# Will this change to a Trainium2 kernel pass its check?

The kernel runs 3 model parts in a row (qwen306, citri, f5) on the 8 cores of one Trainium2 chip. It is written with Tile and Bass and kept as a source tree under src/, which a build step joins into one file. The check builds it, runs it in the instruction-level simulator with the race detector on, and compares the outputs with a reference. The source before the change passes.

## The change

~~~diff
--- a/src/citri/config.py
+++ b/src/citri/config.py
@@ -8,6 +8,6 @@
 POSITIONS = 640
 EPS = 1e-6
 AHEAD = (3, 7)
-WARM = {"halo": 7, "gelu": 8, "pool": (2, 4), "gate": (5, 6)}
+WARM = {"halo": 7, "gelu": 8, "pool": (2, 4), "gate": (0, 6)}
 EDGE = 52
 
--- a/src/citri/plan.py
+++ b/src/citri/plan.py
@@ -24,8 +24,8 @@
     "g16": (20928, [P, 6], BF16),
     "cx0": (51648, [P, 3, 88], BF16),
     "cx1": (52192, [P, 3, 88], BF16),
-    "cy0": (52736, [P, 3, 88], BF16),
-    "cy1": (22880, [P, 3, 88], BF16),
+    "cy0": (53760, [P, 3, 88], BF16),
+    "cy1": (54304, [P, 3, 88], BF16),
     "part": (20992, [P, 6], F32),
     "parts": (21024, [P, 8, 6], F32),
     "pool": (21216, [P, 6], F32),
--- a/src/schedule.py
+++ b/src/schedule.py
@@ -50,23 +50,23 @@
         halo.gather(k, x, 2)
 def citri(k):
     t, f = k.t, k.f
-    with exchange(k, t["parts"][:]) as x:
+    mod = (f["mod"][:].rearrange("p (r f) -> p r f", r=8), f["modS"][:], "R p f -> S p R f")
+    with exchange(k, t["parts"][:], mod[0], sems=2) as x:
         block(k, 0)
         sums(k, x)
+        x.all_gather(mod, sem=1)
     gate(k, 0, "fup3")
-    mod = (f["mod"][:].rearrange("p (r f) -> p r f", r=8), f["modS"][:], "R p f -> S p R f")
     entry = [(f["hA"][:].rearrange("p r k t -> p r (k t)"), f["hS"][:].rearrange("p k t -> p (k t)"), "R p f -> S p R f"), (f["rsA"][:], f["rsS"][:], "R p f -> S p R f")]
     y0 = qwen_output.rows(k, 64, 128)
-    with exchange(k, t["parts"][:], *(out for out, _, _ in (mod, *entry)), *(out[:, 1:] for out, _ in y0), sems=5) as x:
-        x.all_gather(mod, sem=1)
+    with exchange(k, t["parts"][:], *(out for out, _, _ in entry), *(out[:, 1:] for out, _ in y0), sems=4) as x:
         block(k, 1)
         sums(k, x)
-        x.to_zero(y0, sem=4)
+        x.to_zero(y0, sem=3)
         gate(k, 1, None, lambda s: setup.prepare(k, s), lambda s, i, ready: setup.mean(k, s, i, ready))
         f5_attention.centre(k)
-        x.gather_each(entry[0], sem=2)
+        x.gather_each(entry[0], sem=1)
         f5_attention.norm(k)
-        x.gather_each(entry[1], sem=3, wait=True)
+        x.gather_each(entry[1], sem=2, wait=True)
         citri_output.own_rows(k)
 def f5(k):
     f, rows = k.f, (citri_output.rows(k), qwen_output.rows(k, 0, 64))
~~~

## Review

Nothing has been printed yet beyond the change itself, which moves the mod all-gather, moves cy0 and cy1, and alters WARM gate. Which files make up src/, so that the definitions behind exchange, WARM and the plan can be found?

~~~text
$ wc -l src/*
     1 src/NAME
   206 src/build.py
    12 src/citri/config.py
    81 src/citri/gate.py
    43 src/citri/halo.py
   196 src/citri/mix.py
    28 src/citri/output.py
    57 src/citri/plan.py
    29 src/common/arena.py
    85 src/common/attend.py
    67 src/common/consts.py
    57 src/common/exchange.py
    20 src/common/kit.py
    17 src/common/mm.py
    36 src/common/norm.py
    45 src/common/order.py
    13 src/common/softmax.py
    48 src/common/stream.py
     6 src/common/warm.py
   176 src/f5/attention.py
    11 src/f5/config.py
   147 src/f5/mlp.py
     7 src/f5/output.py
    62 src/f5/plan.py
    92 src/f5/setup.py
    12 src/main.py
    54 src/qwen306/attention.py
    12 src/qwen306/config.py
   132 src/qwen306/mlp.py
    61 src/qwen306/oproj.py
    14 src/qwen306/output.py
    63 src/qwen306/plan.py
   161 src/qwen306/qkv.py
    34 src/qwen306/start.py
    86 src/schedule.py
  2171 total
~~~

The list shows src/common/exchange.py with 57 lines, and the change passes a different sems count and a mod output to exchange. What does exchange do at entry, at exit and for each gather?

~~~text
$ cat -n src/common/exchange.py | sed -n '1,57p'
1	from contextlib import contextmanager
2	from concourse import mybir
3	from concourse.replica_groups import CoreAddress, get_dma_mask_from_physical, logical_to_physical_core_id
4	ALL = [list(range(8))]
5	@contextmanager
6	def exchange(k, *outs, stream=None, sems=1):
7	    with k.tc.collective(replica_groups=ALL, shared_outs=list(outs), sems=sems, stream=stream, alternate_barrier_sems=True) as cc:
8	        yield Group(k, cc)
9	class Group:
10	    def __init__(self, k, cc):
11	        self.k, self.cc = k, cc
12	    def all_to_all(self, pairs, pattern, sem=0):
13	        inc = sum(self.cc.remote_dma_broadcast_einops(out, src, remote_sem=self.cc.sems[sem], rearrange=pattern) for out, src in pairs)
14	        self.cc.wait_inc(self.cc.sems[sem], inc, acquire=[out for out, _ in pairs])
15	    def all_gather(self, *moves, sem=0):
16	        inc = sum(self.cc.remote_dma_broadcast_einops(out, src, remote_sem=self.cc.sems[sem], repeat=pattern) for out, src, pattern in moves)
17	        self.cc.wait_inc(self.cc.sems[sem], inc, acquire=[out for out, _, _ in moves])
18	    def gather_each(self, *moves, sem=0, wait=False):
19	        for got, (out, src, pattern) in zip(self.cc.sems[sem:], moves):
20	            inc = self.cc.remote_dma_broadcast_einops(out, src, remote_sem=got, repeat=pattern)
21	            self.cc.wait_inc(got, inc, acquire=[out], block_collective=wait and out is moves[-1][0])
22	    def arms(self):
23	        for arm in self.k.tc.SwitchCoreId([mybir.EngineType.Pool]):
24	            rank, me = arm.logical % 8, arm.pa.phys
25	            def route(to, frm=me, arm=arm, rank=rank):
26	                phys = logical_to_physical_core_id(arm.logical - rank + to, arm.node_id_4)
27	                at = CoreAddress.from_physical(phys)
28	                return dict(pid=at.pnc, routing_id=at.rid, dma_engine_mask=get_dma_mask_from_physical(frm, phys))
29	            yield arm, rank, route
30	    def to_partner(self, *moves):
31	        for _, rank, route in self.arms():
32	            way = route(rank ^ 1)
33	            for sem, (out, src) in zip(self.cc.sems, moves):
34	                self.cc.remote_dma(out, src, remote_sem=sem, **way)
35	            got = way["dma_engine_mask"].bit_count()
36	        for sem, (out, _) in zip(self.cc.sems, moves):
37	            self.cc.wait_inc(sem, got, acquire=[out])
38	    def enter_zero(self, *outs):
39	        for _, rank, _ in self.arms():
40	            if not rank:
41	                self.cc.wait_entry_barrier(synchronizes=list(outs))
42	    def to_zero(self, *moves, sem=0, after=None, entered=False):
43	        for arm, rank, route in self.arms():
44	            if not rank and not entered:
45	                self.cc.wait_entry_barrier(synchronizes=[out[:, 1:] for move in moves for out, _ in move])
46	            for got, move in zip(self.cc.sems[sem:], moves):
47	                if rank:
48	                    way = route(0)
49	                    sent = {} if after is None else dict(local_sem=self.cc.sems[after])
50	                    for out, src in move:
51	                        self.cc.remote_dma(out[:, rank], src, remote_sem=got, **way, **sent)
52	                    if sent:
53	                        self.cc.wait_inc(sent["local_sem"], len(move) * way["dma_engine_mask"].bit_count(), acquire_for_writing=[src for _, src in move], block_collective=True)
54	                else:
55	                    peers = [logical_to_physical_core_id(arm.logical + r, arm.node_id_4) for r in range(1, 8)]
56	                    inc = sum(route(0, frm=p)["dma_engine_mask"].bit_count() for p in peers)
57	                    self.cc.wait_inc(got, inc * len(move), acquire=[out[:, 1:] for out, _ in move])
~~~

The list shows src/citri/plan.py with 57 lines, and the change moves cy0 and cy1 in it. Which tiles have byte ranges that meet the new places of cy0 and cy1?

~~~text
$ cat -n src/citri/plan.py | sed -n '1,57p'
1	from src.citri.config import EDGE
2	from src.common.arena import BF16, F32, P, WORK
3	TABLE = {
4	    "dg0": (53760, [P, 30, 128], BF16),
5	    "dg1": (61440, [P, 30, 128], BF16),
6	    "xc0": (4096, [P, 6, 96], BF16),
7	    **{f"y16{g}": (5248 + 576 * g, [P, 3, 96], BF16) for g in range(2)},
8	    "eS": (6400, [P, 2, EDGE], BF16),
9	    "eA": (49152, [P, 12, 2, EDGE], BF16),
10	    "pre0": (8576, [P, 4, 92], F32),
11	    "cen": (10784, [P, 6, 92], F32),
12	    "sq": (35328, [P, 6, 128], BF16),
13	    "pre1": (14112, [P, 4, 92], F32),
14	    "bias": (15616, [P, 12], F32),
15	    "mean": (15680, [P, 92], F32),
16	    "rstd": (10048, [P, 92], F32),
17	    "h": (70080, [P, 6, 94], BF16),
18	    "hid": (71264, [P, 12, 94], BF16),
19	    "yb": (16384, [P, 6, 92], F32),
20	    "x1": (18592, [P, 6, 92], F32),
21	    "lsb": (16064, [P, 2, 6], F32),
22	    "sums": (20800, [P, 12, 2], F32),
23	    "g1": (20896, [P, 6], F32),
24	    "g16": (20928, [P, 6], BF16),
25	    "cx0": (51648, [P, 3, 88], BF16),
26	    "cx1": (52192, [P, 3, 88], BF16),
27	    "cy0": (52736, [P, 3, 88], BF16),
28	    "cy1": (22880, [P, 3, 88], BF16),
29	    "part": (20992, [P, 6], F32),
30	    "parts": (21024, [P, 8, 6], F32),
31	    "pool": (21216, [P, 6], F32),
32	    "pool16": (21248, [P, 6], BF16),
33	    "z16": (21280, [P, 1], BF16),
34	    "gate": (21312, [P, 6], F32),
35	    "lsh": (21344, [P, 2, 6], F32),
36	    "rs": (21408, [P, 1], F32),
37	    "diag": (21440, [P, 92], F32),
38	    "y1T": (21824, [P, 6, 88], BF16),
39	}
40	IN_RING = {"y1all": (33024, [P, 8, 768], BF16)}
41	ELSEWHERE = {"cup12": WORK + 36864, "cdown10": WORK + 43008}
42	def loads(ins):
43	    def cut(k):
44	        return lambda t: t[:, 0:3072].rearrange("p (k n) -> p k n", k=k)
45	    def rows(w):
46	        return w.rearrange("(k p) n -> p k n", p=P)
47	    out = []
48	    for b in (0, 1):
49	        for j in range(3):
50	            out.append((f"cup{b}{j}", 3072, [(cut(6), rows(ins[f"citri_w_up{b}"][:, 512 * j : 512 * (j + 1)]))]))
51	        for j in range(3):
52	            out.append((f"cdown{b}{j}", 3072, [(cut(4), rows(ins[f"citri_w_down{b}"][512 * j : 512 * (j + 1), :]))]))
53	        out.append((f"cse{b}", 1344, [
54	            (lambda t: t[:, 0:576].rearrange("p (k n) -> p k n", k=6), rows(ins[f"citri_w_sq{b}"])),
55	            (lambda t: t[0:96, 576:1344], ins[f"citri_w_ex{b}"][:, :]),
56	        ]))
57	    return out
~~~

The list shows src/citri/gate.py with 81 lines, and the change alters WARM gate from (5, 6) to (0, 6). What does gate do with the pooled sums and the warm counts?

~~~text
$ cat -n src/citri/gate.py | sed -n '1,80p'
1	from concourse import mybir
2	from src.citri.mix import conv, last_column, three
3	from src.common.mm import chain, cols
4	from src.common.order import Section
5	from src.common.warm import warm
6	from src.citri.config import AHEAD, COLS, CT, POSITIONS, WARM
7	ALU, ACT, AX = mybir.AluOpType, mybir.ActivationFunctionType, mybir.AxisListType
8	class Ahead:
9	    def __init__(self, k, s):
10	        self.k, self.s, self.acc, self.got = k, s, k.arena.bank(0)[:, 0 : COLS[1]], []
11	    def conv(self, g):
12	        k, s = self.k, self.s
13	        done = conv(k, s, 1, AHEAD[g], lambda i: k.t[f"y16{g}"][:, i % 3, :], g)
14	        s.act.need(done)
15	        self.got.append(s.act(k.nc.scalar.copy(k.t[f"cy{g}"][:], three(k.arena.bank(AHEAD[g]), COLS[1]))))
16	        s.ends_at(self.got[g], k.arena.psum[AHEAD[g] // 2])
17	        s.ends_at(done, k.t[f"y16{g}"])
18	        return done
19	    def mean(self):
20	        for name, first in (("cx", True), ("cy", False)):
21	            for i in range(CT):
22	                self.s.pe.need(None if first else self.got[i // 3])
23	                self.k.nc.tensor.matmul(self.acc, self.k.consts.ones[:], self.k.t[f"{name}{i // 3}"][:, i % 3, :], start=first and i == 0, stop=False)
24	    def gated(self, ready):
25	        s, t = self.s, self.k.t
26	        s.pe.need(ready)
27	        for i in range(CT):
28	            m = self.k.nc.tensor.matmul(self.acc, t["g16"][:, i : i + 1].to_broadcast([128, 128]), t[f"cy{i // 3}"][:, i % 3, :], start=False, stop=i == CT - 1)
29	        s.ends_at(s.pe(m), self.k.arena.psum[0], *(t[x] for x in ("cx0", "cx1", "cy0", "cy1", "g16", "dg1")), self.k.consts.ones)
30	def gate(k, b, fill, during=None, behind=None):
31	    nc, t, c, ar = k.nc, k.t, k.consts, k.arena
32	    n = COLS[b]
33	    with Section(k, f"citri_gate{b}") as s:
34	        if b:
35	            during(s)
36	            x, yb, rest = t["x1"][:, :, 2 : 2 + n], t["yb"][:, :, 0:n], t["cen"][:, :, 0:n]
37	            ready = s.dve(nc.vector.tensor_tensor(out=rest, in0=yb, in1=x, op=ALU.add))
38	        else:
39	            last_column(k, s, 1)
40	            ahead = Ahead(k, s)
41	            s.sp.need(ahead.conv(0))
42	            k.stream.pump(s, fill)
43	        warm(k, s, WARM["pool"][b], 6)
44	        total = m = s.dve(nc.vector.tensor_reduce(out=t["pool"][:], in_=t["parts"][:].rearrange("p r f -> p f r"), axis=AX.X, op=ALU.add))
45	        s.dve.need(m)
46	        m = s.dve(nc.vector.scalar_tensor_tensor(out=t["pool16"][:], in0=t["pool"][:], scalar=1.0 / POSITIONS, in1=c.span(f"b_down{b}"), op0=ALU.mult, op1=ALU.add))
47	        w, _ = k.stream.use(s, f"cse{b}")
48	        s.pe.need(m)
49	        z = ar.bank(4)[0:96, 16:17]
50	        s.dve.need(s.pe(chain(s, z, [(cols(w.t, i, 96), t["pool16"][:, i : i + 1]) for i in range(CT)])))
51	        m = s.dve(nc.vector.tensor_scalar(out=t["z16"][0:96, :], in0=z, scalar1=c.col(f"b_sq{b}")[0:96, :], scalar2=0.0, op0=ALU.add, op1=ALU.max))
52	        if b == 0:
53	            ahead.conv(1)
54	        s.pe.need(m)
55	        gate, at = ar.bank(4)[:, 24:30], c.where[f"b_ex{b}"][1]
56	        nc.tensor.matmul(gate, c.ident[:], c.cols16[:, at : at + CT], start=True, stop=False)
57	        for i in range(CT):
58	            m = nc.tensor.matmul(gate[:, i : i + 1], w.t[0:96, 576 + 128 * i : 704 + 128 * i], t["z16"][0:96, :], start=False, stop=i == CT - 1)
59	        last = s.pe(m)
60	        if b == 0:
61	            ahead.mean()
62	        warm(k, s, WARM["gate"][b], 6)
63	        s.act.need(last)
64	        ex = s.act(nc.scalar.activation(t["gate"][:], gate, ACT.Tanh, scale=0.5))
65	        s.dve.need(ex)
66	        if b:
67	            s.dve.need(ready)
68	            for i in range(CT):
69	                m = s.dve(nc.vector.scalar_tensor_tensor(out=t["y1T"][:, i, :], in0=yb[:, i, :], scalar=t["gate"][:, i : i + 1], in1=rest[:, i, :], op0=ALU.mult, op1=ALU.add))
70	                behind(s, i, m)
71	            s.ends_at(m, t["y1T"], t["x1"], t["yb"], t["cen"])
72	        else:
73	            m = s.dve(nc.vector.tensor_scalar(out=t["g1"][:], in0=t["gate"][:], scalar1=1.0, scalar2=None, op0=ALU.add))
74	            s.ends_at(m, t["g1"])
75	            s.act.need(ex)
76	            ahead.gated(s.act(nc.scalar.activation(t["g16"][:], t["gate"][:], ACT.Copy, scale=2.0**-10)))
77	        k.stream.free(s, f"cse{b}", last)
78	        s.ends_at(ex, ar.psum[2])
79	        s.ends_at(last, c.cols16, c.ident)
80	        s.ends_at(m, *(t[x] for x in ("pool", "pool16", "z16", "gate")), c.cols[1], c.cols[2])
~~~

The list shows src/citri/mix.py with 196 lines, likely the home of the block. Where do the block's tiles get written and read?

~~~text
$ cat -n src/citri/mix.py | sed -n '1,80p'
1	from concourse import mybir
2	from src.common.mm import blocks, chain, cols
3	from src.common.norm import rstd_diagonal, spread
4	from src.common.order import Section
5	from src.common.warm import warm
6	from src.citri.config import A_AT, AHEAD, B_AT, C, COLS, CT, EPS, HT, TAPS, WARM
7	from src.citri.halo import blank_outside, own_columns
8	from src.f5 import setup as f5
9	ALU, ACT, AX = mybir.AluOpType, mybir.ActivationFunctionType, mybir.AxisListType
10	BACK = 1024.0 / C
11	def diagonals(k, s, b, part):
12	    for i in range(10 * part, 10 * part + 10):
13	        m = s.dve(k.nc.vector.tensor_scalar(out=k.t[f"dg{b}"][:, i, :], in0=k.consts.ident[:], scalar1=k.consts.col(f"taps{b}", i), scalar2=None, op0=ALU.mult))
14	    s.ends_at(m, k.t[f"dg{b}"], k.consts.cols[1], k.consts.ident)
15	def sums(k, x):
16	    x.all_gather((k.t["parts"][:], k.t["part"][:], "R p f -> S p R f"))
17	def y_of(k, b, i):
18	    return cols(k.arena.bank(0), i, COLS[b]) if i < 3 else k.arena.bank((1, 5, 4)[i - 3])[:, 0 : COLS[b]]
19	def three(bank, n):
20	    return bank[:, 0 : 3 * n].rearrange("p (k n) -> p k n", k=3)
21	def conv(k, s, b, bank, x, g):
22	    n, dg = COLS[b], k.t[f"dg{b}"]
23	    for i in range(3 * g, 3 * g + 3):
24	        m = chain(s, cols(k.arena.bank(bank), i % 3, n), [(dg[:, j * CT + i, :], x(i)[:, j : j + n]) for j in range(TAPS)])
25	    return s.pe(m)
26	def layer_scale(k, s):
27	    nc, t, c = k.nc, k.t, k.consts
28	    for b in (0, 1):
29	        m = s.dve(nc.vector.tensor_scalar(out=t["lsh"][:, b, :], in0=c.span(f"ls{b}"), scalar1=0.5, scalar2=None, op0=ALU.mult))
30	    s.dve.need(m)
31	    for b in (0, 1):
32	        m = s.dve(nc.vector.tensor_tensor(out=t["lsb"][:, b, :], in0=t["lsh"][:, b, :], in1=c.span(f"b_down{b}"), op=ALU.mult))
33	    s.ends_at(m, t["lsh"], t["lsb"])
34	def last_column(k, s, b):
35	    n = COLS[b]
36	    m = s.dve(k.nc.vector.tensor_copy(k.t["h"][:, :, n : n + 1], k.consts.span(f"b_a{b}").unsqueeze(2)))
37	    s.ends_at(m, k.t["h"])
38	    return m
39	def centred(k, s):
40	    nc, t, c, ar, n = k.nc, k.t, k.consts, k.arena, COLS[0]
41	    xc, tap = t["xc0"], c.where["taps0"][1]
42	    own = own_columns(k, s)
43	    warm(k, s, WARM["halo"], 4)
44	    s.pe.need(own)
45	    wide = lambda i: c.cols16[:, tap + i : tap + i + 1].to_broadcast([128, 128])
46	    m = chain(s, ar.bank(2)[:, 0:n], [(wide(j * CT + i), xc[:, i, j : j + n]) for i in range(CT) for j in range(TAPS)])
47	    s.act.need(s.pe(m))
48	    m = s.act(nc.scalar.activation(t["mean"][:, 0:n], ar.bank(2)[:, 0:n], ACT.Copy, scale=-1.0 / C))
49	    s.dve.need(m)
50	    last_column(k, s, 0)
51	    for g in range(2):
52	        done = conv(k, s, 0, g, lambda i: xc[:, i, :], g)
53	        s.dve.need(done)
54	        cen = s.dve(nc.vector.tensor_tensor(out=t["cen"][:, 3 * g : 3 * g + 3, 0:n], in0=three(ar.bank(g), n), in1=t["mean"][:, 0:n].unsqueeze(1).to_broadcast([128, 3, n]), op=ALU.add))
55	        yield cen
56	    s.ends_at(done, t["dg0"], c.cols16)
57	    s.ends_at(cen, ar.psum[0], t["mean"])
58	def joined(k, s):
59	    nc, t, n = k.nc, k.t, COLS[1]
60	    for g in range(2):
61	        bank = three(k.arena.bank(AHEAD[g]), n)
62	        for i in range(3 * g, 3 * g + 3):
63	            m = s.dve(nc.vector.scalar_tensor_tensor(out=t["cen"][:, i, 0:n], in0=bank[:, i % 3, :], scalar=t["g1"][:, i : i + 1], in1=t[f"cx{g}"][:, i % 3, :], op0=ALU.mult, op1=ALU.add))
64	        cen = t["cen"][:, 3 * g : 3 * g + 3, 0:n]
65	        s.dve.need(m)
66	        m = s.dve(nc.vector.scalar_tensor_tensor(out=cen, in0=k.arena.bank(0)[:, 0:n].unsqueeze(1).to_broadcast([128, 3, n]), scalar=-BACK, in1=cen, op0=ALU.mult, op1=ALU.add))
67	        yield m
68	    s.ends_at(m, t["cx0"], t["cx1"], k.arena.psum[0])
69	def block(k, b):
70	    nc, t, c, ar = k.nc, k.t, k.consts, k.arena
71	    n = COLS[b]
72	    part = lambda name, g: t[name][:, 3 * g : 3 * g + 3, 0:n]
73	    with Section(k, f"citri_mix{b}") as s:
74	        if b == 0:
75	            layer_scale(k, s)
76	            cond = f5.silu_cond(k, s)
77	        sq, h = [], []
78	        gain = c.span(f"g_a{b}").unsqueeze(2)
79	        for g, cen in enumerate(joined(k, s) if b else centred(k, s)):
80	            s.act.need(cen)
~~~

mod and modS belong to the f5 table, and the change places mod's gather one exchange earlier. Which offsets do mod and modS have in src/f5/plan.py, and who shares them?

~~~text
$ cat -n src/f5/plan.py | sed -n '1,62p'
1	from src.common.arena import BF16, F32, P
2	from src.f5.config import PARTS, WIDE
3	KEPT = {
4	    "turn": (5504, [P, P], BF16),
5	    "cosT": (6144, [P, 512], BF16),
6	    "sinT": (7168, [P, 512], BF16),
7	}
8	TABLE = {
9	    "cnat": (74240, [P, 2, 4, 32], BF16),
10	    "c32": (66048, [32, 2, 512], BF16),
11	    "spread": (68096, [32, P], BF16),
12	    "th": (16128, [P, 8], F32),
13	    "sc16": (16160, [P, 8], BF16),
14	    "modS": (58944, [P, 6], F32),
15	    "mod": (58976, [P, 48], F32),
16	    "mod1": (59168, [P, 16], F32),
17	    "mb": (59232, [P, 16], F32),
18	    "bias": (59296, [P, 3], F32),
19	    "rs": (59328, [P, 1], F32),
20	    "sh16": (59360, [P, 8], BF16),
21	    "wt": (59392, [P, 384], F32),
22	    "xb": (0, [P, 8, 64], F32),
23	    "cen": (2048, [P, 8, 64], F32),
24	    "nrm": (4096, [P, 8, 64], F32),
25	    "sq": (6144, [P, 8, 64], BF16),
26	    "hS": (7168, [P, 6, 64], BF16),
27	    "rsS": (7936, [P, 64], F32),
28	    "rsA": (2048, [P, 8, 64], F32),
29	    "hA": (22880, [P, 8, 6, 64], BF16),
30	    "qn": (36864, [P, 3, 512], F32),
31	    "qb": (16384, [P, 3, 512], BF16),
32	    "t1": (59392, [P, 2, 512], BF16),
33	    "t2": (61440, [P, 2, 512], BF16),
34	    "qkT": (63488, [P, 2, 512], BF16),
35	    "V": (65536, [P, 4, 2, 66], BF16),
36	    "dg": (70912, [P, 64], F32),
37	    "row": (20480, [P, 2, 128], BF16),
38	    "mix": (20992, [P, 2, 128], BF16),
39	    "peak": (21504, [P, 8], BF16),
40	    "rinv": (21536, [P, 8], F32),
41	    "probT": (24576, [P, 2, 1024], BF16),
42	    "mS": (28800, [P, 8, 64], BF16),
43	    "mA": (29824, [P, 8, 64], BF16),
44	    "x2": (30848, [P, 8, 64], F32),
45	    "h2": (61440, [P, 8, 66], BF16),
46	    "bup": (60928, [P, 16], F32),
47	    "hid": (67840, [P, 16, 64], BF16),
48	    "y2T": (69888, [P, 8, 64], BF16),
49	    "x16": (71168, [P, 8, 64], BF16),
50	    **{f"y2all{i}": (36864 + 4096 * i, [64, 8, WIDE], BF16) for i in range(PARTS)},
51	}
52	def loads(ins):
53	    def cut(k, a=0, b=None):
54	        return lambda t: t[:].rearrange("p (k n) -> p k n", k=k)[:, :, a:b]
55	    def rows(w):
56	        return w.rearrange("(k p) n -> p k n", p=P)
57	    out = [(f"fmod{j}", 3072, [(cut(4), rows(ins["f5_w_mod"][512 * j : 512 * (j + 1), :]))]) for j in range(2)]
58	    out.append(("fqkv", 3072, [(cut(8, 128 * j, 128 * (j + 1)), rows(ins[f"f5_w_{n}"])) for j, n in enumerate("qkv")]))
59	    out += [(f"fwo{j}", 4096, [(cut(4), rows(ins["f5_w_o"][512 * j : 512 * (j + 1), :]))]) for j in range(2)]
60	    out += [(f"fup{j}", 4096, [(cut(8), rows(ins["f5_w_up"][:, 512 * j : 512 * (j + 1)]))]) for j in range(4)]
61	    out += [(f"fdown{j}", 4096, [(cut(4), rows(ins["f5_w_down"][512 * j : 512 * (j + 1), :]))]) for j in range(4)]
62	    return out
~~~

Block 0 calls silu_cond and gate 1 calls prepare and mean. Where in src/f5/setup.py is modS written and mod read?

~~~text
$ cat -n src/f5/setup.py | sed -n '1,80p'
1	from concourse import mybir
2	from src.common.mm import blocks, chain, cols, turn_blocks
3	from src.f5.config import GATE_A, GATE_M, KT, SCALE, SCALE_A, SCALE_M, SHIFT_A
4	ALU, ACT = mybir.AluOpType, mybir.ActivationFunctionType
5	def load(k, s):
6	    for j, n in enumerate(("f5_cos", "f5_sin")):
7	        m = s.dma(k.loads[2], k.f["cnat"][:, j], k.ins[n].rearrange("(i p) f -> p i f", p=128))
8	    s.ends_at(m, k.f["cnat"])
9	def tables(k, s):
10	    nc, f, ar = k.nc, k.f, k.arena
11	    a = s.pool(nc.gpsimd.memset(f["turn"][:], 0.0))
12	    b = s.pool(nc.gpsimd.memset(f["spread"][:], 0.0))
13	    s.pool.need(a, b)
14	    for odd, fill in ((1, 1.0), (0, -1.0)):
15	        half = f["turn"][:].rearrange("p (i e) -> p i e", e=2)[:, :, odd]
16	        turn = s.pool(nc.gpsimd.affine_select(out=half, in_=half, pattern=[[-2, 64]], compare_op=ALU.not_equal, fill=fill, base=odd - 1, channel_multiplier=1))
17	    wide = f["spread"][:].rearrange("p (h i e) -> p h i e", h=2, e=2)
18	    spread = s.pool(nc.gpsimd.affine_select(out=wide, in_=wide, pattern=[[0, 2], [-1, 32], [0, 2]], compare_op=ALU.not_equal, fill=1.0, base=0, channel_multiplier=1))
19	    s.dve.need(s.pe(turn_blocks(s, ar.bank16(7), [f["cnat"][:, j, i, :] for j in range(2) for i in range(4)])))
20	    m = s.dve(nc.vector.tensor_copy(f["c32"][:].rearrange("p j n -> p (j n)"), ar.bank16(7)[0:32, :]))
21	    for j, n in enumerate(("cosT", "sinT")):
22	        yield
23	        s.pe.need(m, spread)
24	        s.dve.need(s.pe(nc.tensor.matmul(ar.bank(7), f["spread"][:], f["c32"][:, j, :], start=True, stop=True)))
25	        m = s.dve(nc.vector.tensor_copy(f[n][:], ar.bank(7)))
26	    s.ends_at(turn, f["turn"])
27	    s.ends_at(m, f["spread"], f["cnat"], f["c32"], f["cosT"], f["sinT"], ar.psum[3])
28	def silu_cond(k, s):
29	    nc, f, cond = k.nc, k.f, k.consts.span("f5_cond")
30	    m = s.act(nc.scalar.activation(f["th"][:], cond, ACT.Tanh, scale=0.5))
31	    s.dve.need(m)
32	    m = s.dve(nc.vector.scalar_tensor_tensor(out=f["th"][:], in0=f["th"][:], scalar=1.0, in1=cond, op0=ALU.add, op1=ALU.mult))
33	    s.dve.need(m)
34	    m = s.dve(nc.vector.tensor_scalar(out=f["sc16"][:], in0=f["th"][:], scalar1=0.5, scalar2=None, op0=ALU.mult))
35	    s.ends_at(m, f["th"], f["sc16"], k.consts.cols[2])
36	    return m
37	def modulate(k, s, acc, ready):
38	    f = k.f
39	    s.pe.need(ready)
40	    w = [k.stream.use(s, f"fmod{j}") for j in range(2)]
41	    s.pe.need(*[loaded for _, loaded in w])
42	    for i in range(6):
43	        m = chain(s, acc[:, i : i + 1], [(cols(blocks(w[kk // 4][0].t, 4)[:, kk % 4, :], i), f["sc16"][:, kk : kk + 1]) for kk in range(KT)])
44	    last = s.pe(m)
45	    for j in range(2):
46	        k.stream.free(s, f"fmod{j}", last)
47	    s.ends_at(last, f["sc16"])
48	    return last
49	def keep(k, s, acc, done):
50	    s.dve.need(done)
51	    m = s.dve(k.nc.vector.tensor_tensor(out=k.f["modS"][:], in0=acc, in1=k.consts.span("f5_b_mod"), op=ALU.add))
52	    s.ends_at(m, k.f["modS"], k.consts.cols[2])
53	    return m
54	def derived(k, s):
55	    nc, f, c = k.nc, k.f, k.consts
56	    for j, (scale, gate, bias) in enumerate(((SCALE_A, GATE_A, "f5_b_o"), (SCALE_M, GATE_M, "f5_b_down"))):
57	        nc.vector.tensor_scalar(out=f["mod1"][:, 8 * j : 8 * j + 8], in0=f["mod"][:, 8 * scale : 8 * scale + 8], scalar1=1.0, scalar2=None, op0=ALU.add)
58	        m = s.dve(nc.vector.tensor_tensor(out=f["mb"][:, 8 * j : 8 * j + 8], in0=f["mod"][:, 8 * gate : 8 * gate + 8], in1=c.span(bias), op=ALU.mult))
59	    s.ends_at(m, f["mod"], f["mod1"], f["mb"], c.cols[2])
60	    return m
61	def prepare(k, s):
62	    nc, f, c = k.nc, k.f, k.consts
63	    item, loaded = k.stream.use(s, "fqkv")
64	    w, acc = blocks(item.t, KT), k.arena.bank(3)
65	    sh = s.dve(nc.vector.tensor_copy(f["sh16"][:], f["mod"][:, 8 * SHIFT_A : 8 * SHIFT_A + 8]))
66	    s.pe.need(loaded, sh)
67	    for j in range(3):
68	        m = chain(s, acc[:, j : j + 1], [(cols(w[:, kk, :], j), f["sh16"][:, kk : kk + 1]) for kk in range(KT)])
69	    shifted = s.pe(m)
70	    s.dve.need(derived(k, s), shifted)
71	    for j, (n, scale) in enumerate((("q", 1.0), ("k", SCALE), ("v", 1.0))):
72	        m = s.dve(nc.vector.tensor_scalar(out=f["bias"][:, j : j + 1], in0=acc[:, j : j + 1], scalar1=c.col(f"f5_b_{n}"), scalar2=scale, op0=ALU.add, op1=ALU.mult))
73	    s.ends_at(m, f["bias"], k.arena.psum[1], c.cols[2])
74	    s.ends_at(shifted, f["sh16"], item.t)
75	def scale_weights(k, s):
76	    nc, f, m = k.nc, k.f, None
77	    item = k.stream.use(s, "fqkv")[0]
78	    w, gain = blocks(item.t, KT), lambda i: f["mod1"][:, i : i + 1]
79	    for i in range(6):
80	        if i < 2:
~~~

src/f5/plan.py puts modS at 58944 and mod at 58976, inside dg0 (53760 plus 7680). Open: mod entry against dg0 reads, cy0 and cy1 neighbours, sem counts. Where does Tile define collective and its entry barrier?

~~~text
$ grep -rnE 'def collective|shared_outs|wait_entry_barrier|alternate_barrier_sems|block_collective|def wait_inc' lib/concourse
(library or docs, not printed)
~~~

The search pointed to lines 692 to 806 of lib/concourse/tile.py. What does wait_inc order when block_collective is false?

~~~text
$ cat -n lib/concourse/tile.py | sed -n '684,763p'
(library or docs, not printed)
~~~

Those lines leave open what shared_outs holds. Where does the TileContext method collective describe shared_outs, and the wait for earlier accesses?

~~~text
$ grep -rnE 'shared_outs|wait_entry_barrier|entry barrier' lib/concourse/tile.py
(library or docs, not printed)
~~~

The search pointed to lib/concourse/tile.py line 2342. What does the collective text say on when its ready signal is sent and on accesses of shared outputs traced after it?

~~~text
$ cat -n lib/concourse/tile.py | sed -n '2329,2408p'
(library or docs, not printed)
~~~

By the collective text, the shared buffers go with step one of the barrier, or with step two where the groups are HBM pairs; how a later read of those bytes is taken it does not say. What do lines 2425 to 2504, around shared_aps at line 2429, do with them?

~~~text
$ cat -n lib/concourse/tile.py | sed -n '2425,2504p'
(library or docs, not printed)
~~~

Lines 2480 to 2488 of lib/concourse/tile.py hand shared_aps to the first signal as its release list, except on HBM pairs. mod (58976 to 59168) lies on dg0 entries 20 and 21, since 53760 plus 21 times 256 is 59136, and block 0 reads dg0 behind the new signal. Does the check report that overlap as an unordered access?

## Verdict

1. The change declares mod in the first citri exchange and sends it there, moves cy0 and cy1 into dg0's bytes, and alters WARM gate.
2. mod and dg0: mod takes 58976 to 59168 (48 F32), dg0 takes 53760 to 61440. They share entries 20 and 21 of dg0. The convolutions at src/citri/mix.py lines 24 and 52 read all 30 entries in block 0.
3. Before: the exchange naming mod opened after block 0 and gate 0, so its ready signal, which releases shared_outs (lib/concourse/tile.py lines 2480 to 2488), followed these reads. Now it is traced ahead of block(k, 0), with high priority, so nothing read here makes it follow block 0's dg0 reads. A peer sends mod after its own modS (src/f5/setup.py line 51) and its own parts send. The parts wait_inc has no block_collective, so nothing makes that send follow this core's convolution. This should fire as a race, though the landing likely comes later in time.
4. cy0 and cy1 (53760 to 54832): the copy at gate.py lines 14 and 15 needs PE's conv(0), queued behind block 0's dg0 reads. mod does not reach them. This point is closed.
5. Slots: parts 0, mod 1; then entry 1 and 2, y0 3, within four. Counts stay separate. Slot reuse by later exchanges was not read through and stays open, weighed low.

Forecast: data race.

## The check

~~~text
tile_stack_qwen306_citri_f5.py: 33 modules, 1999 lines
E   concourse.bass_interp.WorkerRaceCondition: Worker process crashed during simulation: 1 (exit code 1), 2 (exit code 1), 3 (exit code 1), 4 (exit code 1), 5 (exit code 1), 6 (exit code 1), 7 (exit code 1), 8 (exit code 1)
E   Worker 1 raised bass_rust.RaceCondition: Multi-core race on timed_kernel/f_mod_213: prior op issued by core 0, current op issued by core 5 (detected on core 0)
E   WRITE(timed_kernel/f_mod_213) without proper synchronization with prior op READ(timed_kernel/c_dg0_170) which is core 0 PE instruction #1416, but this WRITE is only synchronized with core 0 PE instructions through #1357.
E   Prior Instruction I-4297 :  PE Matmult out=[dt.float32@pair0_set+184:[[1024, 128], [1, 92]]] in=[dt.bfloat16@timed_kernel/c_xc0_172_set+195:[[576, 128], [1, 92]], dt.bfloat16@timed_kernel/c_dg0_170_set+2560:[[3840, 128], [1, 128]]] start_tensor_calc=False stop_tensor_calc=False tile_size=(128, 128) tile_position=(0, 0)  layer=timed_kernel
E   Current Instruction I-4741 :  PL RemoteDMABroadcastHostgenTriggerAnt wait:S[lane_pe]>=107 out=[dt.float32@timed_kernel/f_mod_213_set:[[48, 128], [1, 48]]] in=[dt.float32@timed_kernel/f_modS_212_set:[[6, 128], [1, 6]]] contiguous_bytes=24 remote_sem=137 remote_sem_name=collective_7_88 local_sem_update=SyncUpdate(sync_type='semaphore', id=146, ant_name='DMAHOSTGEN3_88', update_mode='sem-add-imm', update_value=16, update_reg=None) src_stride_d=0 src_stride_i=262144 src_stride_j=0 dst_stride_s=24 dst_stride_i=262144 dst_stride_j=0 dim_i=128 dim_j=1 dst_shared=False cce=0 cce_dtype=0 replica_group_size=8 port_peer_only=False  layer=timed_kernel
E   Prior READ AP: PhysicalAccessPattern(ap=[[3840, 128], [1, 128]], offset=2560, dtype=dt.bfloat16, dynamic_ap_info=None, memref='timed_kernel/c_dg0_170', memsetref='timed_kernel/c_dg0_170_set', shape_register=None, bass_ap=None)
E   Current WRITE AP: PhysicalAccessPattern(ap=[[48, 128], [1, 6]], offset=30, dtype=dt.float32, dynamic_ap_info=None, memref='timed_kernel/f_mod_213', memsetref='timed_kernel/f_mod_213_set', shape_register=None, bass_ap=None)
E   Shadow view of prior READ:903
E   Shadow view of current WRITE:1841
E   Prior Instruction Traceback:
E     File "test_sim_stack_qwen306_citri_f5.py", line 1161, in test_tile_stack_qwen306_citri_f5
E       _rtest()
E     File "test_sim_stack_qwen306_citri_f5.py", line 867, in test_tile_stack_qwen306_citri_f5
E       _ret = tile_stack_qwen306_citri_f5_kernel(tc, ins, outs)
E     File "src/main.py:12, in tile_stack_qwen306_citri_f5_kernel
E       schedule__run(common_kit__Kit(tc, ins, outs, stack))
E     File "src/schedule.py:32, in schedule__run
E       schedule__citri(k)
E     File "src/schedule.py:55, in schedule__citri
E       citri_mix__block(k, 0)
E     File "src/citri/mix.py:79, in citri_mix__block
E       for g, cen in enumerate(citri_mix__joined(k, s) if b else citri_mix__centred(k, s)):
E     File "src/citri/mix.py:52, in citri_mix__centred
E       done = citri_mix__conv(k, s, 0, g, lambda i: xc[:, i, :], g)
E     File "src/citri/mix.py:24, in citri_mix__conv
E       m = common_mm__chain(s, common_mm__cols(k.arena.bank(bank), i % 3, n), [(dg[:, j * citri_config__CT + i, :], x(i)[:, j : j + n]) for j in range(citri_config__TAPS)])
E     File "src/common/mm.py:5, in common_mm__chain
E       m = s.kit.nc.tensor.matmul(acc, lhs, rhs, start=first and i == 0, stop=not more and i == len(pairs) - 1)
E   Current Instruction Traceback:
E     File "test_sim_stack_qwen306_citri_f5.py", line 1161, in test_tile_stack_qwen306_citri_f5
E       _rtest()
E     File "test_sim_stack_qwen306_citri_f5.py", line 867, in test_tile_stack_qwen306_citri_f5
E       _ret = tile_stack_qwen306_citri_f5_kernel(tc, ins, outs)
E     File "src/main.py:12, in tile_stack_qwen306_citri_f5_kernel
E       schedule__run(common_kit__Kit(tc, ins, outs, stack))
E     File "src/schedule.py:32, in schedule__run
E       schedule__citri(k)
E     File "src/schedule.py:57, in schedule__citri
E       x.all_gather(mod, sem=1)
E     File "src/common/exchange.py:16, in all_gather
...
E       trigger = self.tc.nc.gpsimd.remote_dma_broadcast_einops(
E     File "concourse/bass.py", line 830, in remote_dma_broadcast_einops
E   (The other workers' errors are in this exception's `raised`, and on stderr.)
1 failed
~~~

## Finding the cause

The answer is yes: the race names a WRITE of f_mod against a READ of c_dg0 on core 0, so moving mod to bytes outside dg0 is one remedy to try with the earlier exchange kept. The c and f tables leave 52736 to 53760 free once cy0 moves, except for y2all, whose size was not read. What are PARTS, WIDE and other placements?

~~~text
$ grep -rnE 'PARTS =|WIDE =|\.at\(|alloc_sbuf|ELSEWHERE|WORK|KEEP' src
src/citri/config.py:4:WIDE = 96
src/citri/plan.py:2:from src.common.arena import BF16, F32, P, WORK
src/citri/plan.py:41:ELSEWHERE = {"cup12": WORK + 36864, "cdown10": WORK + 43008}
src/schedule.py:6:from src.common.arena import KEEP
src/schedule.py:25:    k.f = plan(fplan.TABLE, "f") | plan(fplan.KEPT, "f", KEEP)
src/schedule.py:27:    k.stream.plan(cplan.loads(k.ins), cplan.ELSEWHERE)
src/common/arena.py:5:KEEP = RING
src/common/arena.py:6:WORK = KEEP + 8192
src/common/arena.py:14:        self.warm = self.at("warm", [P, 512], BF16, KEEP + 4480)
src/common/arena.py:21:        t = self.nc.alloc_sbuf_tensor_at(name, list(shape), dtype, offset=self.base + offset)
src/common/arena.py:24:    def plan(self, table, prefix, base=WORK):
src/common/arena.py:25:        return {n: self.at(f"{prefix}_{n}", shape, dtype, base + off) for n, (off, shape, dtype) in table.items()}
src/common/stream.py:20:            item.t = self.kit.arena.at(f"w_{name}", [P, cols], BF16, item.at)
src/common/consts.py:2:from src.common.arena import BF16, F32, KEEP, P
src/common/consts.py:8:        self.ident = at("ident", [P, P], BF16, KEEP)
src/common/consts.py:9:        self.ones = at("ones", [P, P], BF16, KEEP + 256)
src/common/consts.py:10:        self.mask = at("mask", [P, P], BF16, KEEP + 512)
src/common/consts.py:11:        self.rows = [at(f"rows{i}", [P, P], BF16, KEEP + 768 + 256 * i) for i in range(3)]
src/common/consts.py:12:        self.cols = [at(f"cols{i}", [P, P], F32, KEEP + 1536 + 512 * i) for i in range(3)]
src/common/consts.py:13:        self.eps6 = at("eps6", [P, 1], F32, KEEP + 3072)
src/common/consts.py:14:        self.minus_half = at("minus_half", [P, 1], F32, KEEP + 3104)
src/common/consts.py:15:        self.ident32 = at("ident32", [P, P], F32, KEEP + 3200)
src/common/consts.py:16:        self.ones32 = at("ones32", [P, P], F32, KEEP + 3712)
src/common/consts.py:17:        self.cols16 = at("cols16", [P, P], BF16, KEEP + 4224)
src/f5/config.py:7:PARTS, WIDE = 4, 256
~~~

The exchanges, not only the tables, decide when other cores may write near the new place of mod. Which lines of src open exchanges with y2all or touch mod outside the lines already printed?

~~~text
$ grep -rnE 'y2all|exchange\(k|\["mod"\]|f\["mod' src
src/schedule.py:41:    with exchange(k, q["mixRB"][:], q["mixRA"][:], sems=2) as x:
src/schedule.py:47:    with exchange(k, q["partR0"][:], q["partR1"][:], k.t["eA"][:], sems=3) as x:
src/schedule.py:53:    mod = (f["mod"][:].rearrange("p (r f) -> p r f", r=8), f["modS"][:], "R p f -> S p R f")
src/schedule.py:54:    with exchange(k, t["parts"][:], mod[0], sems=2) as x:
src/schedule.py:61:    with exchange(k, t["parts"][:], *(out for out, _, _ in entry), *(out[:, 1:] for out, _ in y0), sems=4) as x:
src/schedule.py:73:    with exchange(k, f["mA"][:], *(out[:, 1:] for move in rows for out, _ in move), sems=4) as x:
src/schedule.py:80:    parts = [(f[f"y2all{i}"][:], f[f"y2all{i}"][:, 0]) for i in range(PARTS)]
src/schedule.py:81:    with exchange(k, *(out[:, 1:] for out, _ in parts), stream="out", sems=PARTS) as x:
src/qwen306/mlp.py:69:    with exchange(k, q["h2P"][:]) as x:
src/common/exchange.py:6:def exchange(k, *outs, stream=None, sems=1):
src/f5/output.py:7:            (nc.sync, nc.scalar)[part % 2].dma_start(out=out[:, WIDE * part : WIDE * part + WIDE].rearrange("(r t) d -> t r d", t=64), in_=f[f"y2all{part}"][:])
src/f5/mlp.py:20:    return f["mod"][:, 8 * chunk + i : 8 * chunk + i + 1]
src/f5/mlp.py:25:    s.dve(nc.vector.tensor_copy(f["h2"][:, :, 64:65], f["mod"][:, 8 * SHIFT_M : 8 * SHIFT_M + 8].unsqueeze(2)))
src/f5/mlp.py:58:        h.append(s.dve(nc.vector.tensor_tensor(out=f["h2"][:, a, 0:64], in0=f["cen"][:, a, :], in1=wide(f["mod1"][:, 8:16][:, a]), op=ALU.mult)))
src/f5/mlp.py:60:    s.ends_at(h[1], f["mod1"])
src/f5/mlp.py:124:        m = s.act(nc.scalar.copy(f[f"y2all{part}"][:, 0], rows))
src/f5/mlp.py:125:        s.ends_at(m, f[f"y2all{part}"], ar.psum[0], ar.psum[3])
src/f5/mlp.py:146:    s.ends_at(y[-1], f["xb"], f["mod"], f["y2T"], ar.psum[1], ar.psum[2], c.ident)
src/f5/setup.py:51:    m = s.dve(k.nc.vector.tensor_tensor(out=k.f["modS"][:], in0=acc, in1=k.consts.span("f5_b_mod"), op=ALU.add))
src/f5/setup.py:52:    s.ends_at(m, k.f["modS"], k.consts.cols[2])
src/f5/setup.py:57:        nc.vector.tensor_scalar(out=f["mod1"][:, 8 * j : 8 * j + 8], in0=f["mod"][:, 8 * scale : 8 * scale + 8], scalar1=1.0, scalar2=None, op0=ALU.add)
src/f5/setup.py:58:        m = s.dve(nc.vector.tensor_tensor(out=f["mb"][:, 8 * j : 8 * j + 8], in0=f["mod"][:, 8 * gate : 8 * gate + 8], in1=c.span(bias), op=ALU.mult))
src/f5/setup.py:59:    s.ends_at(m, f["mod"], f["mod1"], f["mb"], c.cols[2])
src/f5/setup.py:65:    sh = s.dve(nc.vector.tensor_copy(f["sh16"][:], f["mod"][:, 8 * SHIFT_A : 8 * SHIFT_A + 8]))
src/f5/setup.py:78:    w, gain = blocks(item.t, KT), lambda i: f["mod1"][:, i : i + 1]
src/f5/setup.py:87:    s.ends_at(m, item.t, f["wt"], f["mod1"])
src/f5/plan.py:50:    **{f"y2all{i}": (36864 + 4096 * i, [64, 8, WIDE], BF16) for i in range(PARTS)},
~~~

The stream places weights, and ELSEWHERE puts cup12 and cdown10 in WORK. Which bytes can the ring and ELSEWHERE tiles of src/common/stream.py cover?

~~~text
$ cat -n src/common/stream.py | sed -n '1,48p'
1	from src.common.arena import BF16, P, RING
2	from src.common.order import Section
3	SEMS = 12
4	class Item:
5	    def __init__(self, name, cols, parts):
6	        self.name, self.cols, self.parts = name, cols, parts
7	        self.at = self.t = self.sem = self.mark = self.section = self.freed = None
8	class Stream:
9	    def __init__(self, kit):
10	        self.kit = kit
11	        self.sems = [kit.tc.alloc_semaphore(f"ring{i}") for i in range(SEMS)]
12	        self.items, self.order, self.issued, self.head = {}, [], 0, 0
13	    def plan(self, loads, elsewhere={}):
14	        for name, cols, parts in loads:
15	            self.items[name] = item = Item(name, cols, parts)
16	            item.at, item.sem = elsewhere.get(name), self.sems[len(self.order) % SEMS]
17	            if item.at is None:
18	                item.at = self.head if self.head + 2 * cols <= RING else 0
19	                self.head = item.at + (2 * cols + 31) // 32 * 32
20	            item.t = self.kit.arena.at(f"w_{name}", [P, cols], BF16, item.at)
21	            self.order.append(item)
22	    def overwritten(self, item):
23	        end = item.at + 2 * item.cols
24	        return [o for o in self.order[: self.order.index(item)] if o.at < end and item.at < o.at + 2 * o.cols]
25	    def fill(self, last):
26	        with Section(self.kit, f"stream_{last}") as s:
27	            self.pump(s, last)
28	    def pump(self, s, last, engine=None):
29	        while self.issued < len(self.order):
30	            item = self.order[self.issued]
31	            self.issued += 1
32	            for before in self.overwritten(item):
33	                assert before.freed, f"{item.name} would overwrite {before.name}, still in use"
34	                if before.freed[0] is s:
35	                    s.sp.need(before.freed[1])
36	            for view, src in item.parts:
37	                item.mark = s.dma(item.sem, view(item.t), src, engine)
38	            item.section = s
39	            s.ends_at(item.mark, item.t)
40	            if item.name == last:
41	                return item
42	    def use(self, s, name):
43	        item = self.items[name]
44	        assert item.section is not None, f"{name} is not loaded yet"
45	        return item, (item.mark if item.section is s else None)
46	    def free(self, s, name, mark):
47	        self.items[name].freed = (s, mark)
48	        s.ends_at(mark, self.items[name].t)
~~~

PARTS is 4 and WIDE 256, so y2all ends at 36864 plus 4 times 4096, which is 53248; the stream ring ends at RING, and ELSEWHERE ends at 43008 plus 6144, which is 49152. No other exchange names mod. Does the kernel pass with mod at 53504, between cx1 and dg0?

The message names a WRITE of f_mod by core 5 without order after a READ of c_dg0 by PE on core 0, at src/citri/mix.py line 24 from line 52. mod lies at 58976 to 59168 (src/f5/plan.py line 15), inside dg0, 53760 to 61440. The change lists mod at src/schedule.py line 54, so the ready signal that lets peers write it is traced before block(k, 0), while block 0 still has all of dg0 to read. Core 5's send at line 57 is printed with a wait for lane_pe at 107, and the message covers core 0's PE through #1357, short of the READ at #1416. With mod at 53504 to 53696 it lies past cx1 (ends 52720) and y2all (ends 53248), and before dg0 and cy0 (53760).

~~~diff
--- a/src/f5/plan.py
+++ b/src/f5/plan.py
@@ -12,7 +12,7 @@
     "th": (16128, [P, 8], F32),
     "sc16": (16160, [P, 8], BF16),
     "modS": (58944, [P, 6], F32),
-    "mod": (58976, [P, 48], F32),
+    "mod": (53504, [P, 48], F32),
     "mod1": (59168, [P, 16], F32),
     "mb": (59232, [P, 16], F32),
     "bias": (59296, [P, 3], F32),
~~~

The race on f_mod should go away and the kernel likely passes, since the tables read show no other tile at 53504 to 53696 and mod is still sent in the first citri exchange. A risk is an order the scheduler refuses, or reuse of slots by later exchanges.

~~~text
tile_stack_qwen306_citri_f5.py: 33 modules, 1999 lines
Relative error of output 0 in the simulator: 3.041e-03
Relative error of output 1 in the simulator: 3.607e-03
Relative error of output 2 in the simulator: 4.467e-03
1 passed
~~~

## Why

In src/schedule.py the change lists mod in the exchange at line 54, ahead of block(k, 0), and sends it at line 57. mod lay at 58976 to 59168, inside dg0 (53760 to 61440), which the block 0 convolutions at src/citri/mix.py lines 24 and 52 still had to read. The first run raised RaceCondition: a WRITE of f_mod issued by core 5 was synchronized with core 0's PE only through #1357, while the READ of c_dg0 was #1416. Moving mod alone to 53504, with the earlier exchange kept, passed; so, given the early opening, the shared bytes are isolated as the cause.

Here, mod's exchange opened ahead of block 0 raced while mod shared dg0's bytes; what held was opening it after block 0 and gate 0, as before the change, or placing mod outside dg0.

Read before the verdict: src/common/exchange.py:1-57, src/citri/plan.py:1-57, src/citri/gate.py:1-80, src/citri/mix.py:1-80, src/f5/plan.py:1-62, src/f5/setup.py:1-80, lib/concourse/tile.py:684-763, lib/concourse/tile.py:2329-2408, lib/concourse/tile.py:2425-2504.
